# Will this change to a Trainium2 kernel pass its check?

The kernel runs 3 model parts in a row (tinystar, lstm, stablelm) on the 8 cores of one Trainium2 chip. It is written with Tile and Bass and kept as a source tree under src/, which a build step joins into one file. The check builds it, runs it in the instruction-level simulator with the race detector on, and compares the outputs with a reference. The source before the change passes.

## The change

~~~diff
--- a/src/duet.py
+++ b/src/duet.py
@@ -56,14 +56,13 @@
         low, high = (0, 1), (2, 3)
         return (
             (self.second_drive, self.pump(3), self.drive(1, low), self.turn(4)),
-            (self.drive(1, high), self.own_inputs, self.columns, self.pump(3), self.drive(2, low), self.turn(2)),
-            (self.product(0), self.first_rows, self.pump(2), self.drive(2, high), self.turned_rows(0), self.turn(4)),
+            (self.drive(1, high), self.own_inputs, self.columns, self.pump(3), self.drive(2, low), self.turn(2), self.decode.prepare),
+            (self.product(0), self.drive(2, (2,)), self.first_rows, self.pump(2), self.drive(2, (3,)), self.turned_rows(0), self.turn(4)),
             (self.statistics, self.pump(3), self.drive(3, (0, 1, 2)), self.turn(2)),
-            (self.own_columns, self.pump(3), self.qkv(0), self.drive(3, (3,))),
-            (self.pump(3), self.qkv(1), self.product(1), self.rotate),
-            (self.queries, self.decode.prepare, self.scores(0), self.pump(3), self.turned_rows(1), self.scores(1), self.rows(0, 1),
-             self.weigh(0), self.weigh(1)),
-            (self.pump(4), self.scores(2), self.scores(3), self.rows(2, 3), self.spread(0), self.spread(1), self.weigh(2), self.weigh(3),
+            (self.own_columns, self.pump(2), self.qkv(0), self.drive(3, (3,))),
+            (self.pump(2), self.qkv(1), self.product(1), self.rotate),
+            (self.queries, self.scores(0), self.pump(3), self.turned_rows(1), self.scores(1), self.rows(0, 1), self.weigh(0), self.weigh(1)),
+            (self.pump(6), self.scores(2), self.scores(3), self.rows(2, 3), self.spread(0), self.spread(1), self.weigh(2), self.weigh(3),
              self.qkv(2), self.mixed(0), self.mixed(1), self.spread(2), self.spread(3), self.product(2)),
         )
     def sends(self):
@@ -111,13 +110,13 @@
             d.new_weights(s, 0)
             d.finish(s, 0)
             d.mix(s, 2)
+            self.turned_rows(2)(s)
             d.mix(s, 3)
+            self.product(3)(s)
             d.new_weights(s, 1)
             d.take(s, 2)
             d.take(s, 3)
             d.finish(s, 1)
-            self.turned_rows(2)(s)
-            self.product(3)(s)
             self.turned_rows(3)(s)
             s.sp.wait(s.dve, s.dve.n)
 
--- a/src/lstm/project.py
+++ b/src/lstm/project.py
@@ -1,6 +1,6 @@
 import concourse.bass as bass
 from src.common import moves
-from src.common.types import P, Alu
+from src.common.types import P, Act
 from src.lstm.config import AHEAD, FT, KT, PER, SEQS
 def own_columns(s, c, p, lane):
     for i, n in enumerate(AHEAD):
@@ -13,18 +13,18 @@
     ps = arena.bank(bank)[:, 0:2 * SEQS]
     s.claim(s.pe, bank)
     for k in range(KT):
-        last = nc.tensor.matmul(ps, lhsT=p.w_own[:, k, :], rhs=p.state[i][:, :, k, :], start=k == 0, stop=k == KT - 1)
-    s.dve.wait(s.pe, s.pe.mark(last))
-    s.claim(s.dve, "yt read")
-    by_core = lambda t: t.rearrange("p (r b) -> p r b", r=8)
+        nc.tensor.matmul(ps, lhsT=p.w_own[:, k, :], rhs=p.state[i][:, :, k, :], start=k == 0, stop=False)
+    last = nc.tensor.matmul(ps, lhsT=c.ident[:], rhs=p.xown[:, 2 * i:2 * i + 2, :], start=False, stop=True)
+    s.act.wait(s.pe, s.pe.mark(last))
+    s.claim(s.act, "yt read")
     for t in range(2):
-        out, x = p.yt[:, t, :].rearrange("p (b r) -> p r b", r=8), by_core(p.xown[:, 2 * i + t, :])
-        last = nc.vector.scalar_tensor_tensor(out, by_core(ps[:, t * SEQS:(t + 1) * SEQS]), p.b_own[:, 0:1], x, Alu.add, Alu.add)
-    n = s.dve.mark(last)
-    s.give(bank, s.dve)
-    s.give("yt", s.dve, n)
-    s.done(s.pe, p.w_own, p.state[i], arena.pairs[bank // 2])
-    s.done(s.dve, p.yt, p.b_own, p.xown, arena.pairs[bank // 2])
+        out, src = p.yt[:, t, :].rearrange("p (b r) -> p r b", r=8), ps[:, t * SEQS:(t + 1) * SEQS].rearrange("p (r b) -> p r b", r=8)
+        last = nc.scalar.activation(out, src, Act.Identity, bias=p.b_own[:, 0:1])
+    n = s.act.mark(last)
+    s.give(bank, s.act)
+    s.give("yt", s.act, n)
+    s.done(s.pe, p.w_own, p.state[i], p.xown, c.ident, arena.pairs[bank // 2])
+    s.done(s.act, p.yt, p.b_own, arena.pairs[bank // 2])
 def turned(s, arena, c, p, i, bank):
     ps = arena.bank16(bank)[0:SEQS, 0:2 * P]
     s.claim(s.pe, bank, "yt")
--- a/src/stablelm/attend.py
+++ b/src/stablelm/attend.py
@@ -13,10 +13,9 @@
         for other, n in self.counts.get((s, *key), ()):
             lane.wait(other, n)
     def prepare(self, s):
-        for px in self.p.px:
-            s.dve.mark(self.nc.vector.memset(px[:], 0.0))
-        self.note(s, s.dve, "cleared")
-        s.done(s.dve, *self.p.px)
+        for t in (self.p.qx, *self.p.px):
+            s.dve.mark(self.nc.vector.memset(t[:], 0.0))
+        s.done(s.dve, self.p.qx, *self.p.px)
     def scores(self, s, g):
         nc, p, bank = self.nc, self.p, SCORES[g]
         s.claim(s.pe, bank)
@@ -77,7 +76,6 @@
         src = p.back[:, g, :].rearrange("p (r s b) -> p r s b", r=2, s=2)
         out = p.px[g][:].rearrange("p r (h s) b -> p h r s b", s=2)
         s.act.wait(s.dve, s.dve.n)
-        self.follow(s, s.act, "cleared")
         for h in range(HEADS):
             rows = slice(h * PER, (h + 1) * PER)
             moves.copy(s, s.dve if h < 2 else s.act, out[rows, h], src[rows])
--- a/src/stablelm/heads.py
+++ b/src/stablelm/heads.py
@@ -74,14 +74,13 @@
     s.done(s.dve, p.conv, p.place, p.stat)
     return k
 def spread(s, arena, c, p, decode):
-    cleared = s.dve.mark(s.lanes.nc.vector.memset(p.qx[:], 0.0))
     ps = arena.bank16(6)[:, 0:2 * P]
     s.claim(s.pe, 6)
     n = moves.turn(s, c, ps, [p.qd[:, t::2] for t in range(2)])
     for h, lane in enumerate((s.dve, s.act, s.dve, s.act)):
         rows = slice(h * PER, (h + 1) * PER)
         src = ps[rows].rearrange("p (t b) -> p t b", b=BATCH)
-        s.give(6, lane, moves.copy_after(s, lane, p.qx[rows, :, h, :], src, (s.pe, n), (s.dve, cleared)))
+        s.give(6, lane, moves.copy_after(s, lane, p.qx[rows, :, h, :], src, (s.pe, n)))
         decode.note(s, lane, "queries")
         s.done(lane, p.qx, arena.pairs[3])
     s.claim(s.pe, 7)
~~~

## Review

The diff reorders Duet's drive, prepare, turned_rows and product calls, moves product's yt write from DVE to ACT, and drops the "cleared" wait. How does src/duet.py order these stages?

~~~text
$ cat -n src/duet.py | sed -n '1,80p'
1	from src.common import norm
2	from src.common.order import Section
3	from src.common.types import Act
4	from src.common.warm import warm
5	from src.lstm import cell, project, start, steps
6	from src.stablelm import attend, heads, load, output
7	class Duet:
8	    def __init__(self, lanes, arena, c, ls, sl, keys, stream, exchange, ins, vectors):
9	        self.lanes, self.arena, self.c, self.ls, self.sl, self.stream, self.exchange = lanes, arena, c, ls, sl, stream, exchange
10	        self.keys, self.decode = keys, attend.Decode(lanes.nc, arena, c, sl)
11	        self.own, self.vectors, self.ins = lanes.dma(), vectors, ins
12	    def turn(self, n):
13	        return lambda s: self.keys.turn(s, n)
14	    def pump(self, n):
15	        return lambda s: self.stream.pump(s, n)
16	    def drive(self, i, quarters, step=(0, 1)):
17	        return lambda s: cell.drive(s, self.arena, self.c, self.ls, i, quarters, step)
18	    def second_drive(self, s):
19	        self.drive(0, range(4), (1,))(s)
20	    def columns(self, s):
21	        load.columns(s, self.arena, self.c, self.sl, 4)
22	    def warm(self, n):
23	        def piece(s):
24	            warm(s, self.arena, 5, self.c.ident[:], self.ls.w_back[:, 0, :], n)
25	            s.done(s.pe, self.c.ident)
26	        return piece
27	    def own_inputs(self, s):
28	        project.own_columns(s, self.c, self.ls, s.dve)
29	    def product(self, i):
30	        return lambda s: project.product(s, self.arena, self.c, self.ls, i, 7)
31	    def turned_rows(self, i):
32	        return lambda s: project.turned(s, self.arena, self.c, self.ls, i, 7)
33	    def first_rows(self, s):
34	        project.first_rows(s, self.arena, self.c, self.ls, 6)
35	    def statistics(self, s):
36	        heads.statistics(s, self.sl)
37	    def own_columns(self, s):
38	        load.own_input(s, self.c, self.sl, self.own)
39	    def qkv(self, part):
40	        return lambda s: heads.project(s, self.arena, self.c, self.sl, part)
41	    def rotate(self, s):
42	        heads.rotate(s, self.sl)
43	    def queries(self, s):
44	        heads.spread(s, self.arena, self.c, self.sl, self.decode)
45	    def scores(self, g):
46	        return lambda s: self.decode.scores(s, g)
47	    def rows(self, *groups):
48	        return lambda s: self.decode.rows(s, *groups)
49	    def weigh(self, g):
50	        return lambda s: self.decode.weigh(s, g)
51	    def spread(self, g):
52	        return lambda s: self.decode.spread(s, g)
53	    def mixed(self, g):
54	        return lambda s: self.decode.mix(s, g)
55	    def pieces(self):
56	        low, high = (0, 1), (2, 3)
57	        return (
58	            (self.second_drive, self.pump(3), self.drive(1, low), self.turn(4)),
59	            (self.drive(1, high), self.own_inputs, self.columns, self.pump(3), self.drive(2, low), self.turn(2)),
60	            (self.product(0), self.first_rows, self.pump(2), self.drive(2, high), self.turned_rows(0), self.turn(4)),
61	            (self.statistics, self.pump(3), self.drive(3, (0, 1, 2)), self.turn(2)),
62	            (self.own_columns, self.pump(3), self.qkv(0), self.drive(3, (3,))),
63	            (self.pump(3), self.qkv(1), self.product(1), self.rotate),
64	            (self.queries, self.decode.prepare, self.scores(0), self.pump(3), self.turned_rows(1), self.scores(1), self.rows(0, 1),
65	             self.weigh(0), self.weigh(1)),
66	            (self.pump(4), self.scores(2), self.scores(3), self.rows(2, 3), self.spread(0), self.spread(1), self.weigh(2), self.weigh(3),
67	             self.qkv(2), self.mixed(0), self.mixed(1), self.spread(2), self.spread(3), self.product(2)),
68	        )
69	    def sends(self):
70	        ls, sl, gather = self.ls, self.sl, self.exchange.gather
71	        rows = lambda i: lambda: self.outputs.rows(self.exchange, ls, i)
72	        tokens, store = lambda: self.outputs.tokens(self.exchange, ls), self.outputs
73	        return ((), (), (lambda: gather(sl.x[:], ls.first[:]),), (), (rows(0),), (), (rows(1), lambda: store.store_rows(0)), (tokens,))
74	    def run(self, outputs):
75	        self.outputs = outputs
76	        lanes, arena, c, ls, sl = self.lanes, self.arena, self.c, self.ls, self.sl
77	        start.send_inputs(ls, self.exchange)
78	        with Section(lanes, "start_state") as s:
79	            start.start_state(s, arena, c, ls)
80	            c.table(s, Act.Exp)
~~~

Lines 55-68 place prepare after queries in piece seven before the change; each piece is a tuple of calls taking s, and line 44 hands decode to spread. How does run wrap the pieces in sections, and what surrounds product(3) and turned_rows(2) in the tail?

~~~text
$ cat -n src/duet.py | sed -n '76,135p'
76	        lanes, arena, c, ls, sl = self.lanes, self.arena, self.c, self.ls, self.sl
77	        start.send_inputs(ls, self.exchange)
78	        with Section(lanes, "start_state") as s:
79	            start.start_state(s, arena, c, ls)
80	            c.table(s, Act.Exp)
81	            load.small(s, self.ins, sl, self.vectors)
82	            self.keys.turn(s, 6)
83	        for n, (pieces, sends) in enumerate(zip(self.pieces(), self.sends())):
84	            steps.run(lanes, arena, c, ls, n, self.exchange, pieces, sends)
85	            if n == 3:
86	                norm.power(lanes, c, sl, self.exchange.cc.last_trigger)
87	                with Section(lanes, "centre") as s:
88	                    heads.turned(s, arena, c, sl)
89	        self.mix()
90	        for half in range(2):
91	            self.exchange.gather(sl.mixall[half][:].rearrange("p r u b -> p r (u b)"), sl.mixt[half][:].rearrange("p u b -> p (u b)"))
92	        for i in range(2, 4):
93	            outputs.rows(self.exchange, ls, i)
94	        outputs.store_tokens()
95	        for i in range(1, 4):
96	            outputs.store_rows(i)
97	        with Section(lanes, "warm") as s:
98	            warm(s, arena, 0, self.c.ident[:], sl.w[2][:, 0:2, :], 5)
99	            s.done(s.pe, sl.w[2], self.c.ident)
100	        for half in range(2):
101	            output.run(lanes, arena, sl, half)
102	            rows = slice(half * 64, half * 64 + 64)
103	            self.exchange.to_first(sl.y2all[half][rows], sl.y2[half][rows], lambda r: sl.y2all[half][rows, r, :])
104	        for half in range(2):
105	            outputs.store_last(sl.y2all[half], half)
106	    def mix(self):
107	        d = self.decode
108	        with Section(self.lanes, "mix") as s:
109	            d.take(s, 0)
110	            d.take(s, 1)
111	            d.new_weights(s, 0)
112	            d.finish(s, 0)
113	            d.mix(s, 2)
114	            d.mix(s, 3)
115	            d.new_weights(s, 1)
116	            d.take(s, 2)
117	            d.take(s, 3)
118	            d.finish(s, 1)
119	            self.turned_rows(2)(s)
120	            self.product(3)(s)
121	            self.turned_rows(3)(s)
122	            s.sp.wait(s.dve, s.dve.n)
~~~

Lines 83-88 show one steps.run per piece, and lines 106-122 show the tail as one Section that ends with s.sp waiting on s.dve. How does Decode attend qx and px: who claims, notes and follows?

~~~text
$ cat -n src/stablelm/attend.py | sed -n '1,80p'
1	from src.common import moves
2	from src.common.types import P, Act, Alu, Axis
3	from src.stablelm.config import CHUNK, E, HEADS, OWN, PARTS, PER, SCALE
4	from src.stablelm.heads import regroup
5	SCORES = MIX = (4, 5, 0, 1)
6	class Decode:
7	    def __init__(self, nc, arena, c, p):
8	        self.nc, self.arena, self.c, self.p = nc, arena, c, p
9	        self.counts = {}
10	    def note(self, s, lane, *key):
11	        self.counts.setdefault((s, *key), []).append((lane, lane.n))
12	    def follow(self, s, lane, *key):
13	        for other, n in self.counts.get((s, *key), ()):
14	            lane.wait(other, n)
15	    def prepare(self, s):
16	        for px in self.p.px:
17	            s.dve.mark(self.nc.vector.memset(px[:], 0.0))
18	        self.note(s, s.dve, "cleared")
19	        s.done(s.dve, *self.p.px)
20	    def scores(self, s, g):
21	        nc, p, bank = self.nc, self.p, SCORES[g]
22	        s.claim(s.pe, bank)
23	        ps = self.arena.bank(bank)[:, 0:P].rearrange("p (h b) -> p h b", b=PER)
24	        for keys in p.keys[PARTS * g:PARTS * (g + 1)]:
25	            s.claim(s.pe, ("turned", keys.name))
26	        self.follow(s, s.pe, "queries")
27	        for b in range(g * PER, (g + 1) * PER):
28	            keys = p.keys[b // CHUNK]
29	            for t in range(2):
30	                last = nc.tensor.matmul(ps[:, :, b % PER], lhsT=keys[:, b % CHUNK, :, t], rhs=p.qx[:, t, :, b], start=b % PER + t == 0,
31	                                        stop=b % PER + t == PER, skip_group_check=True)
32	        s.pe.mark(last)
33	        self.note(s, s.pe, "scored", g)
34	        for keys in p.keys[PARTS * g:PARTS * (g + 1)]:
35	            s.give(keys.name, s.pe)
36	        s.done(s.pe, p.qx, self.arena.pairs[bank // 2], *p.keys[PARTS * g:PARTS * (g + 1)])
37	    def turned_scores(self, g):
38	        return self.arena.bank(SCORES[g])[:, P:2 * P]
39	    def rows(self, s, *groups):
40	        p, counts = self.p, []
41	        for g in groups:
42	            self.follow(s, s.act, "scored", g)
43	            counts.append(moves.copy(s, s.act, p.scores[:, g, :], self.arena.bank(SCORES[g])[:, 0:P]))
44	            s.done(s.act, p.scores, self.arena.pairs[SCORES[g] // 2])
45	        for g, n in zip(groups, counts):
46	            s.pe.wait(s.act, n)
47	            s.pe.mark(self.nc.tensor.transpose(self.turned_scores(g), p.scores[:, g, :], self.c.ident32[:]))
48	            self.note(s, s.pe, "rows", g)
49	            s.done(s.pe, p.scores, self.arena.pairs[SCORES[g] // 2], self.c.ident32)
50	    def weigh(self, s, g):
51	        nc, p, pair = self.nc, self.p, self.arena.pairs[SCORES[g] // 2]
52	        col = lambda i: p.stat[:, i, g:g + 1]
53	        self.follow(s, s.dve, "rows", g)
54	        s.dve.mark(nc.vector.reduce_max(col(1), self.turned_scores(g), axis=Axis.X))
55	        s.dve.wait_self()
56	        n = s.dve.mark(nc.vector.tensor_scalar(col(1), col(1), col(0), -SCALE, Alu.max, Alu.mult))
57	        s.act.wait(s.dve, n)
58	        s.act.mark(nc.scalar.activation(p.weights[:, g, :], self.turned_scores(g), Act.Exp, bias=col(1), scale=SCALE, accum_out=col(3)))
59	        s.act.mark(nc.scalar.activation(col(2), col(0), Act.Exp, bias=col(1), scale=SCALE))
60	        s.give(SCORES[g], s.act)
61	        self.note(s, s.act, "weighed", g)
62	        s.done(s.dve, p.stat, pair)
63	        s.done(s.act, p.stat, p.weights, pair)
64	    def spread(self, s, g):
65	        nc, p = self.nc, self.p
66	        col = lambda i: p.stat[:, i, g:g + 1]
67	        self.follow(s, s.dve, "weighed", g)
68	        s.dve.mark(nc.vector.tensor_tensor(col(4), col(3), col(2), Alu.add))
69	        s.dve.wait_self()
70	        s.dve.mark(nc.vector.reciprocal(col(4), col(4)))
71	        s.dve.wait_self()
72	        s.dve.mark(nc.vector.tensor_scalar(p.weights[:, g, :], p.weights[:, g, :], col(4), None, Alu.mult))
73	        s.dve.mark(nc.vector.tensor_tensor(col(5), col(2), col(4), Alu.mult))
74	        s.dve.wait_self()
75	        s.dve.mark(nc.vector.transpose(p.back[:, g, :], p.weights[:, g, :]))
76	        s.dve.wait_self()
77	        src = p.back[:, g, :].rearrange("p (r s b) -> p r s b", r=2, s=2)
78	        out = p.px[g][:].rearrange("p r (h s) b -> p h r s b", s=2)
79	        s.act.wait(s.dve, s.dve.n)
80	        self.follow(s, s.act, "cleared")
~~~

The diff adds the qx clear to prepare, which clears px already, calls prepare earlier, and moves turned_rows(2) to just after mix(2) and product(3) to just after mix(3). Which banks and engines do spread, mix, take, new_weights and finish claim and give in src/stablelm/attend.py after line 80?

~~~text
$ cat -n src/stablelm/attend.py | sed -n '80,150p'
80	        self.follow(s, s.act, "cleared")
81	        for h in range(HEADS):
82	            rows = slice(h * PER, (h + 1) * PER)
83	            moves.copy(s, s.dve if h < 2 else s.act, out[rows, h], src[rows])
84	        for lane in (s.act, s.dve):
85	            self.note(s, lane, "spread", g)
86	            s.done(lane, p.stat, p.weights, p.back, p.px[g])
87	    def mix(self, s, g):
88	        nc, p, bank = self.nc, self.p, MIX[g]
89	        s.claim(s.pe, bank)
90	        self.follow(s, s.pe, "spread", g)
91	        ps = self.arena.bank(bank)[:, 0:8 * PER]
92	        for b in range(g * PER, (g + 1) * PER):
93	            values, at = p.values[b // CHUNK], b % PER * 8
94	            s.arrived(s.pe, values)
95	            for pair in range(2):
96	                last = nc.tensor.matmul(ps[:, at:at + 8], lhsT=values[:, b % CHUNK, pair * P:(pair + 1) * P], rhs=p.px[g][:, pair, :, b % PER],
97	                                        start=at == 0 and pair == 0, stop=b % PER == PER - 1 and pair == 1, skip_group_check=True)
98	        s.pe.mark(last)
99	        self.note(s, s.pe, "mixed", g)
100	        s.done(s.pe, p.px[g], self.arena.pairs[bank // 2], *p.values[PARTS * g:PARTS * (g + 1)])
101	    def take(self, s, g):
102	        p, pair = self.p, self.arena.pairs[MIX[g] // 2]
103	        src = self.arena.bank(MIX[g])[:, 0:8 * PER].rearrange("p (b h s) -> p s h b", h=HEADS, s=2)
104	        for t, lane in enumerate((s.act, s.dve)):
105	            rows = slice(t * E, (t + 1) * E)
106	            self.follow(s, lane, "mixed", g)
107	            moves.copy(s, lane, p.m1[rows, :, g * PER:(g + 1) * PER], src[rows, t])
108	            self.note(s, lane, "taken", g)
109	            s.give(MIX[g], lane)
110	            s.done(lane, p.m1, pair)
111	    def new_weights(self, s, half):
112	        rows = slice(half * 64, half * 64 + 64)
113	        for g in (2 * half, 2 * half + 1):
114	            self.follow(s, s.dve, "spread", g)
115	        s.dve.wait_self()
116	        s.claim(s.pe, 6)
117	        s.give(6, s.dve, regroup(s, self.p, self.arena.bank(6), self.p.stat[:, 5, :], self.p.stat[:, 6, :], half, rows))
118	    def finish(self, s, half):
119	        nc, p = self.nc, self.p
120	        rows = slice(half * 64, half * 64 + 64)
121	        for g in (2 * half, 2 * half + 1):
122	            self.follow(s, s.pe, "taken", g)
123	        s.claim(s.pe, 2 + half)
124	        ps = self.arena.bank(2 + half)[rows, 0:OWN]
125	        for h in range(HEADS):
126	            last = nc.tensor.matmul(ps[:, h * E:(h + 1) * E], lhsT=p.m1[:, h, rows], rhs=p.stack[:], start=h == 0, stop=h == 3, skip_group_check=True)
127	        n = s.pe.mark(last)
128	        heads = lambda t: t.rearrange("p (h e) -> p h e", e=E)
129	        new = heads(p.qkv[rows, 2 * OWN:])
130	        s.claim(s.dve, "qkv")
131	        s.dve.wait_self()
132	        s.dve.mark(nc.vector.tensor_tensor(heads(p.mix32[rows, :]), new, p.stat[rows, 6, :].unsqueeze(2).to_broadcast([64, HEADS, E]), Alu.mult))
133	        s.dve.wait_self()
134	        s.dve.wait(s.pe, n)
135	        n = s.dve.mark(nc.vector.tensor_tensor(p.mixb[rows, :], p.mix32[rows, :], ps, Alu.add))
136	        s.claim(s.pe, 7)
137	        s.pe.wait(s.dve, n)
138	        out = self.arena.bank16(7)[:, 0:P]
139	        n = moves.turn(s, self.c, out, [p.mixb[rows, u * P:(u + 1) * P] for u in range(2)], rows)
140	        s.give(7, s.dve, moves.copy_after(s, s.dve, p.mixt[half][:].rearrange("p u b -> p (u b)"), out, (s.pe, n)))
141	        s.done(s.pe, p.m1, p.stack, p.mixb, self.c.ident, self.arena.pairs[1], self.arena.pairs[3])
142	        s.hand(s.dve, p.mixt[half])
143	        s.done(s.dve, p.mix32, p.mixb, p.stat, p.qkv, self.arena.pairs[1], self.arena.pairs[3])
~~~

Lines 10-14 key note and follow by section, and lines 79-86 show spread making ACT wait on s.dve.n and follow "cleared" before its copies; qx has no such follow in scores beyond queries. How do claim, give, done, mark and wait in src/common/order.py, imported at duet line 2, order sections?

~~~text
$ cat -n src/common/order.py | sed -n '1,80p'
1	class Lane:
2	    def __init__(self, engine, sem):
3	        self.engine, self.sem, self.n, self.seen = engine, sem, 0, {}
4	    def mark(self, inst, by=1):
5	        inst.then_inc(self.sem, by)
6	        self.n += by
7	        return self.n
8	    def wait(self, other, n):
9	        if n > self.seen.get(other, 0):
10	            self.engine.wait_ge(other.sem, n)
11	            self.seen[other] = n
12	    def wait_self(self):
13	        self.wait(self, self.n)
14	class Lanes:
15	    def __init__(self, tc, dmas):
16	        nc = tc.nc
17	        self.tc, self.nc = tc, nc
18	        self.spare = [tc.alloc_semaphore(f"dma{i}") for i in range(dmas)]
19	        self.pe = Lane(nc.tensor, tc.alloc_semaphore("lane_pe"))
20	        self.act = Lane(nc.scalar, tc.alloc_semaphore("lane_act"))
21	        self.dve = Lane(nc.vector, tc.alloc_semaphore("lane_dve"))
22	        self.pool = Lane(nc.gpsimd, tc.alloc_semaphore("lane_pool"))
23	        self.sp = Lane(nc.sync, None)
24	        self.dmas = []
25	    def dma(self):
26	        lane = Lane(None, self.spare.pop(0))
27	        self.dmas.append(lane)
28	        return lane
29	class Section:
30	    def __init__(self, lanes, name):
31	        self.lanes, self.name, self.keys, self.credits, self.arrivals = lanes, name, {}, {}, {}
32	        self.ends, self.hands, self.banks = {}, [], {}
33	        self.pe, self.act, self.dve, self.pool, self.sp = lanes.pe, lanes.act, lanes.dve, lanes.pool, lanes.sp
34	    def _all(self):
35	        return [self.pe, self.act, self.dve, self.pool, self.sp, *self.lanes.dmas]
36	    def __enter__(self):
37	        for lane in self._all():
38	            lane.n, lane.seen = 0, {}
39	        self.guard = self.lanes.tc.tile_critical(name=self.name, done=self.keys)
40	        self.guard.__enter__()
41	        return self
42	    def done(self, lane, *tensors):
43	        self.banks.update({(lane, t.name): (lane.n, t) for t in tensors if t.name.startswith("banks")})
44	        self.ends.setdefault(lane, {}).update((t.name, t) for t in tensors if not t.name.startswith("banks"))
45	    def hand(self, lane, *tensors, skip=0):
46	        self.hands.append((lane, lane.n + skip, tensors))
47	    def alone(self, c, lane, *tensors):
48	        self.hand(lane, *tensors)
49	        lane.mark(lane.engine.copy(c.spark[:], c.minus_half[:]) if lane is self.act else lane.engine.engine_nop())
50	    def early(self, lane, *tensors):
51	        lane.engine.clobber_nop([lane.engine.lower_ap(t[:]) for t in tensors])
52	    def give(self, what, lane, n=None):
53	        self.credits.setdefault(what, []).append((lane, lane.n if n is None else n))
54	    def claim(self, lane, *what):
55	        for one in what:
56	            for other, n in self.credits.pop(one, ()):
57	                lane.wait(other, n)
58	    def arrived(self, lane, tensor):
59	        for dma, n in self.arrivals.get(tensor.name, ()):
60	            lane.wait(dma, n)
61	    def load(self, lane, out, in_, *tensors, engine=None, run=None):
62	        cap = {"max_dma_last_dim": run} if run else {}
63	        n = lane.mark((engine or self.lanes.nc.sync).dma_start(out=out, in_=in_, **cap), 16)
64	        if tensors:
65	            self.done(lane, *tensors)
66	        return n
67	    def __exit__(self, *args):
68	        if args[0] is None:
69	            for (lane, _), (n, bank) in self.banks.items():
70	                self.keys.setdefault((lane.sem, n), []).append(bank[:])
71	            for lane, n, tensors in self.hands:
72	                self.keys.setdefault((lane.sem, min(n, lane.n)), []).extend(t[:] for t in tensors)
73	            for lane in self._all():
74	                if lane.n:
75	                    self.keys.setdefault((lane.sem, lane.n), []).extend(t[:] for t in self.ends.get(lane, {}).values())
76	        return self.guard.__exit__(*args)
~~~

Lines 36-60 show counts restarting per Section, claim popping its credits, and end keys per lane and tensor. The diff moves product's yt writer to ACT and reads xown on PE. Which lane writes xown in own_columns, and which lanes read yt and give bank 7 in src/lstm/project.py?

~~~text
$ cat -n src/lstm/project.py | sed -n '1,75p'
1	import concourse.bass as bass
2	from src.common import moves
3	from src.common.types import P, Alu
4	from src.lstm.config import AHEAD, FT, KT, PER, SEQS
5	def own_columns(s, c, p, lane):
6	    for i, n in enumerate(AHEAD):
7	        src = p.xt[i][:].rearrange("p r (n f b) -> p n f r b", f=FT, b=PER)[:, :, bass.ds(c.pid % FT, 1)]
8	        out = p.xown[:, i:i + n, :].rearrange("p n (f r b) -> p n f r b", f=1, r=8)
9	        lane.mark((s.lanes.nc.scalar.copy if lane is s.act else s.lanes.nc.vector.tensor_copy)(out, src))
10	    s.done(lane, p.xown, *p.xt)
11	def product(s, arena, c, p, i, bank):
12	    nc = s.lanes.nc
13	    ps = arena.bank(bank)[:, 0:2 * SEQS]
14	    s.claim(s.pe, bank)
15	    for k in range(KT):
16	        last = nc.tensor.matmul(ps, lhsT=p.w_own[:, k, :], rhs=p.state[i][:, :, k, :], start=k == 0, stop=k == KT - 1)
17	    s.dve.wait(s.pe, s.pe.mark(last))
18	    s.claim(s.dve, "yt read")
19	    by_core = lambda t: t.rearrange("p (r b) -> p r b", r=8)
20	    for t in range(2):
21	        out, x = p.yt[:, t, :].rearrange("p (b r) -> p r b", r=8), by_core(p.xown[:, 2 * i + t, :])
22	        last = nc.vector.scalar_tensor_tensor(out, by_core(ps[:, t * SEQS:(t + 1) * SEQS]), p.b_own[:, 0:1], x, Alu.add, Alu.add)
23	    n = s.dve.mark(last)
24	    s.give(bank, s.dve)
25	    s.give("yt", s.dve, n)
26	    s.done(s.pe, p.w_own, p.state[i], arena.pairs[bank // 2])
27	    s.done(s.dve, p.yt, p.b_own, p.xown, arena.pairs[bank // 2])
28	def turned(s, arena, c, p, i, bank):
29	    ps = arena.bank16(bank)[0:SEQS, 0:2 * P]
30	    s.claim(s.pe, bank, "yt")
31	    n = moves.turn(s, c, ps, [p.yt[:, t, :] for t in range(2)])
32	    s.give("yt read", s.pe, n)
33	    s.give(bank, s.act, moves.copy_after(s, s.act, p.y1[i][:].rearrange("p t u -> p (t u)"), ps, (s.pe, n)))
34	    s.done(s.pe, p.yt, c.ident, arena.pairs[bank // 2])
35	    s.hand(s.act, p.y1[i])
36	    s.done(s.act, arena.pairs[bank // 2])
37	def first_rows(s, arena, c, p, bank):
38	    ps = arena.bank16(bank)[:, 0:P]
39	    s.claim(s.pe, bank, "yt")
40	    n = moves.turn(s, c, ps, [p.yt[:].rearrange("p t b -> p (t b)")[:, 0:P]])
41	    s.give(bank, s.dve, moves.copy_after(s, s.dve, p.first[:], ps, (s.pe, n)))
42	    s.done(s.pe, p.yt)
43	    s.hand(s.dve, p.first)
~~~

Lines 5-43 show own_columns writing xown on the passed lane, turned and first_rows reading yt on PE, and turned giving bank 7 on ACT. qx and px are now live from piece two. Where are qx, px, xown, w_own, yt and ident allocated, with what dtype and offset?

~~~text
$ grep -rnE '\b(qx|px|xown|w_own|yt|y1|ident|b_own)\b' src
src/duet.py:24:            warm(s, self.arena, 5, self.c.ident[:], self.ls.w_back[:, 0, :], n)
src/duet.py:25:            s.done(s.pe, self.c.ident)
src/duet.py:98:            warm(s, arena, 0, self.c.ident[:], sl.w[2][:, 0:2, :], 5)
src/duet.py:99:            s.done(s.pe, sl.w[2], self.c.ident)
src/outputs.py:8:        self.y1 = [nc.dram_tensor(f"y1all{i}", [SEQS, 8, 2 * P], BF16) for i in range(STEPS // 2)]
src/outputs.py:10:        return [self.y0[:, :, :], *(t[:, :, :] for t in self.y1)]
src/outputs.py:14:        exchange.to_first(self.y1[i][:, :, :], ls.y1[i][:].rearrange("b t u -> b (t u)"), lambda r: self.y1[i][:, r, :])
src/outputs.py:22:            self.nc.sync.dma_start(out=rows, in_=self.y1[i][:, :, k * P:(k + 1) * P], cond=self.pid < 1)
src/tinystar/start.py:41:        warm(s, arena, 0, c.ident[E:P, :], p.qt[E:P, 0, :], 8)
src/tinystar/start.py:49:        s.done(s.pe, arena.pairs[2], c.ident)
src/tinystar/start.py:58:        s.done(s.pe, p.mask, c.ident)
src/tinystar/start.py:64:        s.done(s.pe, arena.pairs[2], c.ident)
src/tinystar/project.py:59:        s.done(s.pe, p.xn, c.ident)
src/tinystar/project.py:62:        warm(s, arena, 1, c.ident[:], w[:, 0, 0:512], 7)
src/tinystar/ffn.py:33:    awake = lambda n: warm(s, arena, 0, c.ident[:], rhs, n)
src/tinystar/ffn.py:72:        s.done(s.pe, p.mix, p.rows[l], c.ones, pairs[1], c.ident)
src/tinystar/ffn.py:77:        warm(s, arena, 0, c.ident[:], ups[0][:, 0, 0:512], 4)
src/tinystar/ffn.py:82:        s.done(s.pe, p.xn, c.ident, pairs[3], ups[0])
src/tinystar/ffn.py:100:        warm(s, arena, 0, c.ident[:], downs[1][:, 0, 0:512], 4)
src/tinystar/ffn.py:101:        ends = [s.pe.mark(lanes.nc.tensor.matmul(arena.bank(2 + h)[:, 0:part.stop - part.start], lhsT=c.ident[:], rhs=p.partx[:, part], start=False,
src/tinystar/ffn.py:110:        s.done(s.pe, p.hid, p.partx, p.rows[l], pairs[1], c.ident, c.ones)
src/tinystar/attend.py:45:        self.scored[g, m] = s.pe.mark(nc.tensor.matmul(out[:, (tiles - 2) * P:tiles * P], lhsT=self.c.ident[:], rhs=p.mask[:], start=False, stop=True))
src/tinystar/attend.py:61:            last = nc.tensor.matmul(ps[:, m * P:(m + 1) * P], lhsT=p.top[:, 4 * g + m:4 * g + m + 1], rhs=self.c.ident[:], start=m == tiles[0],
src/tinystar/attend.py:76:        last = nc.tensor.matmul(ps[:, :, 0:P], lhsT=self.c.ident[:], rhs=mask, start=False, stop=True, skip_group_check=True)
src/tinystar/attend.py:111:        out, ident = ps.rearrange("p (h m i) -> p m h i", h=PER, i=ROWS), self.c.ident[:].rearrange("p (h i) -> p h i", i=ROWS)
src/tinystar/attend.py:115:            last = nc.tensor.transpose(out[:, m], p.quotient[:, m, :], ident)
src/tinystar/attend.py:125:        s.done(s.pe, p.qt, p.kt, p.kvall[self.l], p.vrow, p.vt, p.top, p.mask, p.maskt, p.quotient, self.c.ident, *p.pt, b01, b23, b45, b67)
src/tinystar/attend.py:138:        warm(s, arena, 4, c.ident[:], p.qt[:, 0, :], 2)
src/tinystar/attend.py:166:        warm(s, arena, 0, c.ident[:], p.qt[:, 0, :], 3)
src/tinystar/load.py:35:    k = s.pe.mark(nc.tensor.transpose(ps, p.vrows[l][:], c.ident[0:n, 0:n]))
src/schedule.py:31:    w_back, w_in, h0a, h0b, c0, b_row, b_in, w_own = lstm_load.loads(ins, c, ls)
src/schedule.py:35:    return [*first, *second[:3], w_back, w_in, h0a, h0b, b_in, w_own, *second[3:], c0, b_row, *keys[:12], *w_q, *w_k, *keys[12:],
src/common/moves.py:6:        last = s.lanes.nc.tensor.transpose(out[0:cols, at:at + n], t, c.ident[rows, rows])
src/common/consts.py:8:        self.ident = region.take("ident", [P, P], BF16)
src/common/consts.py:28:            s.dve.mark(nc.vector.tensor_copy(self.ident[:], ident32[:]))
src/common/consts.py:30:            s.done(s.dve, self.ident, self.ones, self.minus_half, ident32)
src/lstm/start.py:16:    s.done(s.pe, p.y0, c.ident, arena.pairs[3])
src/lstm/start.py:31:    nc.tensor.transpose(ps[:, 0:SEQS], p.c0[:], c.ident[0:SEQS, 0:SEQS])
src/lstm/start.py:32:    n = s.pe.mark(nc.tensor.transpose(ps[:, SEQS:SEQS + 1], p.b_row[:], c.ident[0:1, 0:1]))
src/lstm/start.py:34:    moves.copy(s, s.act, p.b_own[:], ps[:, SEQS:SEQS + 1])
(94 lines in all)
~~~

The list stopped before the plans; consts line 8 gives ident as BF16, lstm/start line 34 writes b_own by a copy. The allocation lines of qx, px, xown, yt remain open. Which offsets, regions and dtypes do the take calls in src/stablelm and src/lstm give them?

~~~text
$ grep -rnE 'self\.(qx|px|xown|w_own|yt|b_own|state|qd|scores|xt)\b.*=|take\("(qx|px|xown|yt)|def (follow|take|split|after)|^class .*(Region|Plan|Arena|Tiles)|over\(|"(qx|px)' src
src/tinystar/plan.py:4:class Plan:
src/schedule.py:27:        load.over(sl.keys[i])
src/schedule.py:30:            load.over(slots[slot])
src/schedule.py:34:            load.over(slots[slot])
src/common/arena.py:12:class Region:
src/common/arena.py:15:    def take(self, name, shape, dtype):
src/common/arena.py:23:class Arena:
src/common/stream.py:3:def split(out, in_, n):
src/common/stream.py:8:    def over(self, *tensors):
src/common/stream.py:26:    def take(self):
src/lstm/plan.py:3:class Plan:
src/lstm/plan.py:5:        src = self.xt[0] if n == 0 else self.xt[1]
src/lstm/plan.py:9:        self.xt = [early.take(f"ls_xt{i}", [P, 8, n * FT * PER], BF16) for i, n in enumerate(AHEAD)]
src/lstm/plan.py:11:        self.state = [act.take(f"ls_state{i}", [P, 2, KT, SEQS], BF16) for i in range(4)]
src/lstm/plan.py:14:        self.xown = arena.place("ls_xown", [P, STEPS, SEQS], BF16, h0t)
src/lstm/plan.py:21:        self.yt = act.take("ls_yt", [P, 2, SEQS], BF16)
src/lstm/plan.py:25:        self.w_own = const.take("ls_w_own", [P, KT, P], BF16)
src/lstm/plan.py:27:        self.b_own = const.take("ls_b_own", [P, 1], F32)
src/stablelm/plan.py:5:class Plan:
src/stablelm/plan.py:26:        self.xown = early.take("sl_xown", [P, OWN], BF16)
src/stablelm/plan.py:35:        self.qd = early.take("sl_qd", [P, OWN], BF16)
src/stablelm/plan.py:36:        self.qx = early.take("sl_qx", [P, 2, HEADS, BATCH], BF16)
src/stablelm/plan.py:42:        self.scores = dead.take("sl_scores", [P, GROUPS, P], F32)
src/stablelm/plan.py:45:        self.px = [dead.take(f"sl_px{g}", [P, 2, 8, PER], BF16) for g in range(GROUPS)]
src/stablelm/attend.py:12:    def follow(self, s, lane, *key):
src/stablelm/attend.py:101:    def take(self, s, g):
~~~

Line 36 takes sl_qx from early and line 45 takes sl_px from dead; lstm/plan line 14 places ls_xown as BF16 at h0t, and line 25 shows w_own BF16. What lies at the offsets of early and dead in src/stablelm/plan.py, and which tiles follow one another there?

~~~text
$ cat -n src/stablelm/plan.py | sed -n '1,62p'
1	from src.common.types import BF16, F32, P
2	from src.stablelm.config import BATCH, CHUNK, GROUPS, HALF, HEADS, KT, OWN, PER, ROT, RUN
3	KB = 1024
4	VALUES = (("ring", 45 * KB), ("ring", 18 * KB), ("ring", 27 * KB), ("ring", 36 * KB), ("raw", 0), ("ring", 0), ("keys", 0), ("keys", 8 * KB))
5	class Plan:
6	    def __init__(self, arena):
7	        const = arena.region("const", skip=14 * KB + 512)
8	        self.rows = const.take("sl_rows", [2 * KT, P], BF16)
9	        self.vec = const.take("sl_vec", [P, 2 * KT], F32)
10	        self.bias = const.take("sl_bias", [P, 3 * OWN], BF16)
11	        self.cs16 = const.take("sl_cs16", [P, 4, ROT], BF16)
12	        self.cs = const.take("sl_cs", [P, 4, ROT], F32)
13	        self.stack = const.take("sl_stack", [P, OWN // HEADS], BF16)
14	        self.place = const.take("sl_place", [P, PER], F32)
15	        self.quarter = const.take("sl_quarter", [P, GROUPS], F32)
16	        self.w = [arena.region("ring", skip=skip * KB).take(f"sl_w{n}", [P, KT, OWN], BF16) for n, skip in (("q", 0), ("k", 9), ("v", 54))]
17	        self.w_o = arena.region("ring", skip=9 * KB).take("sl_w_o", [P, KT, OWN], BF16)
18	        keys = arena.region("keys")
19	        self.keys = [keys.take(f"sl_k{i}", [P, CHUNK, P, 2], BF16) for i in range(BATCH // CHUNK)]
20	        keys = arena.region("keys", skip=P)
21	        self.raw = [keys.take(f"sl_raw{i}", [P, CHUNK, RUN], BF16) for i in range(BATCH // CHUNK)]
22	        places = [(name, skip + at) for name, skip in VALUES for at in (0, 4 * KB)]
23	        self.values = [arena.region(name, skip=skip).take(f"sl_v{i}", [P, CHUNK, RUN], BF16) for i, (name, skip) in enumerate(places)]
24	        early = arena.region("act")
25	        self.x = early.take("sl_x", [P, 8, P], BF16)
26	        self.xown = early.take("sl_xown", [P, OWN], BF16)
27	        self.st = early.take("sl_st", [P, 2, 6], F32)
28	        self.mv = early.take("sl_mv", [P, 2], F32)
29	        self.rstd = early.take("sl_rstd", [P, 1], F32)
30	        self.stat = early.take("sl_stat", [P, 8, GROUPS], F32)
31	        self.ht = arena.region("act", skip=26112).take("sl_ht", [P, KT, P], BF16)
32	        early = arena.region("act", skip=26112 + 4 * KB)
33	        self.qkv = early.take("sl_qkv", [P, 3 * OWN], F32)
34	        self.rot = early.take("sl_rot", [P, 2, 8 * 2 * ROT], F32)
35	        self.qd = early.take("sl_qd", [P, OWN], BF16)
36	        self.qx = early.take("sl_qx", [P, 2, HEADS, BATCH], BF16)
37	        assert early.at <= arena.region("act", skip=36 * KB).at
38	        late = arena.region("act", skip=8 * KB)
39	        self.y2all = [late.take(f"sl_y2all{i}", [P, 8, OWN], BF16) for i in range(2)]
40	        self.xn = arena.region("act", skip=43904).take("sl_xn", [P, HALF], BF16)
41	        dead = arena.region("const", skip=2 * KB)
42	        self.scores = dead.take("sl_scores", [P, GROUPS, P], F32)
43	        self.back = dead.take("sl_back", [P, GROUPS, P], BF16)
44	        self.weights = dead.take("sl_weights", [P, GROUPS, P], BF16)
45	        self.px = [dead.take(f"sl_px{g}", [P, 2, 8, PER], BF16) for g in range(GROUPS)]
46	        self.conv = dead.take("sl_conv", [P, 2, P], F32)
47	        assert dead.at <= arena.region("const", skip=11 * KB).at
48	        late = arena.region("act", skip=16 * KB)
49	        self.m1 = late.take("sl_m1", [P, HEADS, P], BF16)
50	        self.mix32 = late.take("sl_mix32", [P, OWN], F32)
51	        self.mixb = late.take("sl_mixb", [P, OWN], BF16)
52	        self.mixt = [late.take(f"sl_mixt{i}", [P, 2, P // 2], BF16) for i in range(2)]
53	        self.y2 = [late.take(f"sl_y2{i}", [P, OWN], BF16) for i in range(2)]
54	        late = arena.region("act", skip=3 * KB)
55	        self.mixall = [late.take(f"sl_mixall{i}", [P, 8, 2, P // 2], BF16) for i in range(2)]
~~~

Plan lines 41-46 place px after scores, back and weights from const skip 2 KB; lines 32-37 place qx after qkv, rot and qd from act skip 26112 plus 4 KB, ending by 36 KB. Which LSTM tiles occupy those same bytes of const and act in src/lstm/plan.py?

~~~text
$ cat -n src/lstm/plan.py | sed -n '1,50p'
1	from src.common.types import BF16, F32, P
2	from src.lstm.config import AHEAD, FT, HID, KT, PER, SEQS, STEPS
3	class Plan:
4	    def inputs(self, n, k):
5	        src = self.xt[0] if n == 0 else self.xt[1]
6	        return src[:].rearrange("p r (n f b) -> p n f r b", f=FT, b=PER)[:, max(n - 1, 0), k]
7	    def __init__(self, arena):
8	        early = arena.region("act", skip=3072)
9	        self.xt = [early.take(f"ls_xt{i}", [P, 8, n * FT * PER], BF16) for i, n in enumerate(AHEAD)]
10	        act = arena.region("act", skip=12 * 1024)
11	        self.state = [act.take(f"ls_state{i}", [P, 2, KT, SEQS], BF16) for i in range(4)]
12	        h0t = act.at
13	        self.h0t = act.take("ls_h0t", [P, KT, SEQS], BF16)
14	        self.xown = arena.place("ls_xown", [P, STEPS, SEQS], BF16, h0t)
15	        act = arena.region("act", skip=36 * 1024)
16	        self.send = [act.take(f"ls_send{i}", [P, SEQS], BF16) for i in range(2)]
17	        self.cell = [act.take(f"ls_cell{i}", [P, SEQS], F32) for i in range(2)]
18	        self.gate = act.take("ls_gate", [P, 4, SEQS], F32)
19	        self.prod = act.take("ls_prod", [P, 2, SEQS], F32)
20	        self.xsend = act.take("ls_xsend", [P, STEPS, FT, PER], BF16)
21	        self.yt = act.take("ls_yt", [P, 2, SEQS], BF16)
22	        self.y1 = [act.take(f"ls_y1{i}", [SEQS, 2, P], BF16) for i in range(4)]
23	        self.y0 = arena.region("act", skip=46080).take("y0", [P, FT * P], BF16)
24	        const = arena.region("const", skip=11 * 1024)
25	        self.w_own = const.take("ls_w_own", [P, KT, P], BF16)
26	        self.b_in = const.take("ls_b_in", [P, 4 * P], BF16)
27	        self.b_own = const.take("ls_b_own", [P, 1], F32)
28	        raw = arena.region("raw")
29	        self.w_in = raw.take("ls_w_in", [P, KT, 4 * P], BF16)
30	        self.w_back = raw.take("ls_w_back", [P, KT, 4 * P], BF16)
31	        keys = arena.region("keys", skip=60 * 1024 + P)
32	        self.h0 = [keys.take(f"ls_h0{i}", [SEQS, HID // 2], BF16) for i in range(2)]
33	        late = arena.region("ring", skip=62 * 1024)
34	        self.c0 = late.take("ls_c0", [SEQS, P], BF16)
35	        self.b_row = late.take("ls_b_row", [1, P], BF16)
36	        self.first = late.take("ls_first", [P, P], BF16)
~~~

The LSTM act tiles through h0t resume at 36 KB, clear of the qx placement, and w_own starts at 11 KB const, clear of px. Which other tiles take act or const bytes, and what does src/schedule.py list for pump, whose counts the diff shifts from pieces five and six to piece eight?

~~~text
$ grep -rnE 'region\("(act|const)"|\.place\(|over\(|second|slots|\*w_|\*values|\.run\(|Duet\(' src
src/duet.py:18:    def second_drive(self, s):
src/duet.py:58:            (self.second_drive, self.pump(3), self.drive(1, low), self.turn(4)),
src/duet.py:84:            steps.run(lanes, arena, c, ls, n, self.exchange, pieces, sends)
src/duet.py:101:            output.run(lanes, arena, sl, half)
src/tinystar/layers.py:4:    gap = start.run(lanes, arena, c, p, stream, ins, vectors, (*p.rows, *rows))
src/tinystar/layers.py:6:        project.run(lanes, arena, c, p, l, stream, (1, 0)[l])
src/tinystar/layers.py:10:        attend.run(lanes, arena, c, p, l, stream, (13, 14)[l])
src/tinystar/layers.py:12:            start.second_vectors(lanes, arena, c, p)
src/tinystar/layers.py:15:            ffn.run(lanes, arena, c, p, l, stream, exchange, (1, 2, 1))
src/tinystar/layers.py:17:            ffn.run(lanes, arena, c, p, l, stream, exchange, (2, 2, 0), y, tail, lambda s: keys.turn(s, 14))
src/tinystar/start.py:31:    gap = arena.region("act", skip=36 * 1024).take("gap", [P, 2 * P], F32)
src/tinystar/start.py:59:def second_vectors(lanes, arena, c, p):
src/tinystar/project.py:60:        w = p.slots.take()
src/tinystar/project.py:63:        p.slots.free(s, w)
src/tinystar/plan.py:6:        act = arena.region("act")
src/tinystar/plan.py:11:        act = arena.region("act", skip=12 * 1024)
src/tinystar/plan.py:28:        self.htx = [arena.place(f"ts_htx{l}", [P, KT, P], BF16, at) for l, at in enumerate(wkv)]
src/tinystar/plan.py:29:        self.part, self.partx = (arena.place(f"ts_{name}", [P, D], BF16, pt + at) for name, at in (("part", 0), ("partx", 2048)))
src/tinystar/plan.py:34:        self.tokens = arena.region("act", skip=37 * 1024).take("ts_tokens", [P, D], BF16)
src/tinystar/plan.py:35:        const = arena.region("const", skip=2048)
src/tinystar/plan.py:37:        late = arena.region("act", skip=43904)
src/tinystar/plan.py:46:        self.slots = Slots([ring.take(f"ts_w{i}", [P, 6, D], BF16) for i in range(7)])
src/tinystar/ffn.py:51:            p.slots.free(s, weights[g - 1])
src/tinystar/ffn.py:67:        w_o = p.slots.take()
src/tinystar/ffn.py:70:        p.slots.free(s, w_o)
src/tinystar/ffn.py:74:    ups, downs = ([p.slots.take() for _ in range(BLOCKS)] for _ in range(2))
src/tinystar/ffn.py:108:        p.slots.free(s, *downs)
src/tinystar/load.py:51:    loads = [p.slots.load(view("tinystar_w_q"), LONG), p.slots.halves(w_o[0], w_o[1], LONG if l else RUN)]
src/tinystar/load.py:53:    return loads + [p.slots.load(up[:, :, b * D:(b + 1) * D], run) for b in range(BLOCKS)] + [p.slots.load(down[b], run) for b in range(BLOCKS)]
src/schedule.py:21:    first, second = tinystar_load.loads(ins, ts, 0), tinystar_load.loads(ins, ts, 1)
src/schedule.py:25:    slots = ts.slots.tensors
src/schedule.py:27:        load.over(sl.keys[i])
src/schedule.py:30:            load.over(slots[slot])
src/schedule.py:32:    for slot, loads in ((0, w_q), (1, w_k), (6, (c0, *w_v))):
src/schedule.py:34:            load.over(slots[slot])
src/schedule.py:35:    return [*first, *second[:3], w_back, w_in, h0a, h0b, b_in, w_own, *second[3:], c0, b_row, *keys[:12], *w_q, *w_k, *keys[12:],
src/schedule.py:36:            *values[:8], *w_v, *values[8:], *w_o]
src/schedule.py:51:        tinystar.run(lanes, arena, c, ts, stream, exchange, ins, vectors, (ls.b_in, sl.bias), ls.y0, hand_over, keys)
src/schedule.py:52:        Duet(lanes, arena, c, ls, sl, keys, stream, exchange, ins, vectors).run(outputs)
src/common/arena.py:22:        return self.arena.place(name, shape, dtype, at)
(59 lines in all)
~~~

Schedule lines 35-36 list values[:8], w_v, values[8:] and w_o last; tinystar/plan lines 6-37 take act and const, and schedule lines 51-52 run it before Duet. pump(6) is now the largest count in pieces(). Which semaphores do six loads of one section use in src/common/stream.py, and when does pump wait?

~~~text
$ cat -n src/common/stream.py | sed -n '1,75p'
1	RING = 10
2	RUN, LONG = 512, 1536
3	def split(out, in_, n):
4	    return [(out[:, i:i + n], in_[:, i:i + n]) for i in range(0, out.shape[1], n)]
5	class Load:
6	    def __init__(self, tensor, *copies, run=None):
7	        self.tensor, self.copies, self.names, self.run = tensor, copies, [tensor.name], run
8	    def over(self, *tensors):
9	        self.names += [t.name for t in tensors]
10	        return self
11	class Slots:
12	    def __init__(self, tensors):
13	        self.tensors, self.put, self.got = tensors, 0, 0
14	    def free(self, s, *tensors):
15	        s.hand(s.pe, *tensors)
16	        for t in tensors:
17	            s.give(t.name, s.pe)
18	    def load(self, view, run=RUN):
19	        self.put += 1
20	        t = self.tensors[(self.put - 1) % len(self.tensors)]
21	        return Load(t, *split(t[:], view, 1 if run == RUN else 2), run=run)
22	    def halves(self, low, high, run=RUN):
23	        load, n = self.load(low), 1 if run == RUN else 2
24	        half = load.tensor.shape[0] // 2
25	        return Load(load.tensor, *split(load.tensor[0:half], low, n), *split(load.tensor[half:], high, n), run=run)
26	    def take(self):
27	        self.got += 1
28	        return self.tensors[(self.got - 1) % len(self.tensors)]
29	class Stream:
30	    def __init__(self, lanes):
31	        self.lanes = lanes
32	        self.rings = [lanes.dma() for i in range(RING)]
33	        self.loads, self.sent = [], 0
34	    def add(self, loads):
35	        self.loads += loads
36	    def pump(self, s, n=1):
37	        for load in self.loads[self.sent:self.sent + n]:
38	            lane = self.rings[self.sent % RING]
39	            s.sp.wait(lane, lane.n)
40	            s.claim(s.sp, *load.names)
41	            for out, in_ in load.copies:
42	                s.load(lane, out, in_, run=load.run)
43	            s.hand(lane, load.tensor)
44	            s.arrivals.setdefault(load.tensor.name, []).append((lane, lane.n))
45	            self.sent += 1
~~~

Lines 30-45 show ten rings, each load on the next ring, with SP waiting for that ring's last count and the claimed names before issue; six loads therefore take six different semaphores. Cell.drive, steps.run and tinystar's exact extents were not read and stay open. Does the changed kernel pass the check?

## Verdict

1. The change clears qx and px in piece two, moves product's yt write to ACT with xown added on PE, splits drive(2), shifts pumps and moves turned_rows(2) and product(3) forward.
2. Clears: stablelm/plan 32-47 puts qx after qd below 36 KB of act and px in const below 11 KB. lstm/plan 15 and 24 resume at those limits. The "cleared" key carries the section (attend 10-14), and prepare and spread were already in different sections (duet 64-66), so that follow did nothing; done keys (order 69-75) likely order the clears.
3. Bank 7 and yt: the mix order is finish(0), turned(2), product(3), finish(1), turned(3). Each claims the credit of the one before (project 14-33, attend 136-140); product now gives bank and yt from ACT, and ACT claims "yt read". Each wait names an earlier count, so no cycle appears here.
4. The identity product: ident and xown are both BF16 (consts 8, lstm/plan 14), and xown has the column order the old add used.
5. Pumps: both versions total 24. Stream 1-45 gives successive loads ten rings and waits on each ring's count, so pump(6) repeats no semaphore in one call.
6. Open: the split of drive(2), whose banks were not read, and ACT's order in steps.run. Lines 61-62 already split drive(3), which makes failure unlikely. The heaviest risk, px and qx overwritten before use, finds no overlapping LSTM tile.

Forecast: passes.

## The check

~~~text
tile_stack_tinystar_lstm_stablelm.py: 35 modules, 1680 lines
Relative error of output 0 in the simulator: 4.565e-03
Relative error of output 1 in the simulator: 4.891e-03
Relative error of output 2 in the simulator: 5.973e-03
1 passed
~~~

## What the pass rests on

The check passed with three relative errors below 0.006. Product gives "yt" at ACT's count, and first_rows claims "yt" with bank 6, so bank 7's credit cannot stand in there. Does drive(2, (2,)), emitted between them in piece three, make PE wait on ACT?

~~~text
$ grep -rnE 'def |claim|wait|give|follow' src/lstm/cell.py
3:def gate(arena, i, t, q, n=1):
6:def fold(s, p):
10:def drive(s, arena, c, p, i, quarters, steps=(0, 1)):
12:    s.claim(s.pe, ("gates", i % 2))
23:def back(s, arena, p, i, t, state):
32:    s.give(p.w_back.name, s.pe)
34:def advance(s, arena, p, i, t, most, ready):
38:    s.act.wait(s.pe, most)
41:    s.dve.wait(s.act, half)
43:    s.dve.wait(s.act, tan)
45:    s.dve.wait_self()
47:    s.act.wait(s.pe, ready)
49:    s.give(("gates", i % 2), s.act, out)
51:    s.act.wait(s.dve, n)
53:    s.dve.wait_self()
55:    s.dve.wait(s.act, out)
57:    s.dve.wait(s.act, n)
58:    s.dve.wait_self()
~~~

Product's ACT count reaches PE in first_rows through the "yt" credit alone, unless steps.run adds PE waits of its own. Which waits, claims and gives does src/lstm/steps.py emit around the pieces, before and after product(0), and in which order does it run them?

~~~text
$ grep -rnE . src/lstm/steps.py
1:from src.common.order import Section
2:from src.common.warm import warm
3:from src.lstm import cell
4:def run(lanes, arena, c, p, n, exchange, pieces, after):
5:    i, t = divmod(n, 2)
6:    with Section(lanes, f"step{n}") as s:
7:        s.early(s.pe, arena.pairs[i % 2])
8:        if n == 0:
9:            state = p.h0t
10:            cell.back(s, arena, p, 0, 0, state)
11:            warm(s, arena, 4, c.ident[:], p.w_back[:, 0, :], 8)
12:            s.done(s.pe, c.ident)
13:            cell.drive(s, arena, c, p, 0, (0, 1, 2), (0,))
14:            most = s.pe.n
15:            cell.drive(s, arena, c, p, 0, (3,), (0,))
16:            ready = s.pe.n
17:            s.done(s.pe, state)
18:        else:
19:            state = p.state[(n - 1) // 2]
20:            most, ready = cell.back(s, arena, p, i, t, state[:, (n - 1) % 2])
21:            s.hand(s.pe, state)
22:        cell.advance(s, arena, p, i, t, most, ready)
23:        s.sp.wait(s.dve, s.dve.n)
24:        for piece in pieces:
25:            piece(s)
26:    exchange.gather(p.state[i][:, t], p.send[t][:])
27:    for piece in after:
28:        piece()
~~~

Drive claims only ("gates", i % 2) on PE; advance in step 2 gives ("gates", 1), while drive(2) asks for ("gates", 0), so neither steps.run nor cell.drive makes PE wait for product(0)'s ACT count before first_rows. Does withdrawing product's "yt" credit leave the ACT write and PE read of yt unordered?

The give of "yt" in product hands PE the ACT count of the two activations that write yt. In step 2, first_rows claims bank 6 and "yt", whereas product's other credit is under bank 7, so of these two credits only "yt" brings that count to PE before its transpose of yt. Drive(2) lies between them and claims gates 0, which has no credit in that section. Without the give, PE should transpose yt while ACT may still write it, a data race in step 2.

~~~diff
--- a/src/lstm/project.py
+++ b/src/lstm/project.py
@@ -22,7 +22,6 @@
         last = nc.scalar.activation(out, src, Act.Identity, bias=p.b_own[:, 0:1])
     n = s.act.mark(last)
     s.give(bank, s.act)
-    s.give("yt", s.act, n)
     s.done(s.pe, p.w_own, p.state[i], p.xown, c.ident, arena.pairs[bank // 2])
     s.done(s.act, p.yt, p.b_own, arena.pairs[bank // 2])
 def turned(s, arena, c, p, i, bank):
~~~

Data race: the race detector likely reports a RaceCondition on ls_yt between an ACT activation of product(0) and the PE transpose of first_rows in step 2; the build should succeed.

~~~text
tile_stack_tinystar_lstm_stablelm.py: 35 modules, 1679 lines
E   concourse.bass_interp.WorkerRaceCondition: Worker process crashed during simulation: 1 (exit code 1), 2 (exit code 1), 3 (exit code 1), 4 (exit code 1), 5 (exit code 1), 6 (exit code 1), 7 (exit code 1), 8 (exit code 1)
E   Worker 1 raised bass_rust.RaceCondition: Single-core race (core 0)
E   READ(timed_kernel/ls_yt_158) without proper synchronization with prior op WRITE(timed_kernel/ls_yt_158) which is Activation instruction #170, but this READ is only synchronized with Activation instructions through #165.
E   Prior Instruction I-3164 : ACT Activation wait:S[lane_pe]>=212 out=[dt.bfloat16@timed_kernel/ls_yt_158_set:[[192, 128], [1, 8], [8, 12]]] in=[dt.float32@banks67_set+512:[[1024, 128], [1, 96]], dt.float32@timed_kernel/ls_b_own_166_set:[[1, 128], [1, 1]], 1, 0] func=ActivationFunctionType.Identity  layer=timed_kernel
E   Current Instruction I-3180 :  PE Matmult out=[dt.bfloat16@banks67_set:[[2048, 128], [1, 128]]] in=[dt.bfloat16@timed_kernel/ident_265_set:[[128, 128], [1, 128]], dt.bfloat16@timed_kernel/ls_yt_158_set:[[192, 128], [1, 128]]] start_tensor_calc=True stop_tensor_calc=True is_transpose=True tile_size=(128, 128) tile_position=(0, 0)  update:S[lane_pe]++1 layer=timed_kernel
E   Prior WRITE AP: PhysicalAccessPattern(ap=[[192, 128], [1, 8], [8, 12]], offset=0, dtype=dt.bfloat16, dynamic_ap_info=None, memref='timed_kernel/ls_yt_158', memsetref='timed_kernel/ls_yt_158_set', shape_register=None, bass_ap=None)
E   Current READ AP: PhysicalAccessPattern(ap=[[192, 128], [1, 128]], offset=0, dtype=dt.bfloat16, dynamic_ap_info=None, memref='timed_kernel/ls_yt_158', memsetref='timed_kernel/ls_yt_158_set', shape_register=None, bass_ap=None)
E   Shadow view of prior WRITE:1191
E   Shadow view of current READ:1194
E   Prior Instruction Traceback:
E     File "test_sim_stack_tinystar_lstm_stablelm.py", line 1161, in test_tile_stack_tinystar_lstm_stablelm
E       _rtest()
E     File "test_sim_stack_tinystar_lstm_stablelm.py", line 867, in test_tile_stack_tinystar_lstm_stablelm
E       _ret = tile_stack_tinystar_lstm_stablelm_kernel(tc, ins, outs)
E     File "src/main.py:10, in tile_stack_tinystar_lstm_stablelm_kernel
E       schedule__run(tc, ins, outs)
E     File "src/schedule.py:52, in schedule__run
E       duet__Duet(lanes, arena, c, ls, sl, keys, stream, exchange, ins, vectors).run(outputs)
E     File "src/duet.py:83, in run
E       lstm_steps__run(lanes, arena, c, ls, n, self.exchange, pieces, sends)
E     File "src/lstm/steps.py:25, in lstm_steps__run
E       piece(s)
E     File "src/duet.py:30, in <lambda>
E       return lambda s: lstm_project__product(s, self.arena, self.c, self.ls, i, 7)
E     File "src/lstm/project.py:22, in lstm_project__product
E       last = nc.scalar.activation(out, src, common_types__Act.Identity, bias=p.b_own[:, 0:1])
E   Current Instruction Traceback:
E     File "test_sim_stack_tinystar_lstm_stablelm.py", line 1161, in test_tile_stack_tinystar_lstm_stablelm
E       _rtest()
E     File "test_sim_stack_tinystar_lstm_stablelm.py", line 867, in test_tile_stack_tinystar_lstm_stablelm
E       _ret = tile_stack_tinystar_lstm_stablelm_kernel(tc, ins, outs)
E     File "src/main.py:10, in tile_stack_tinystar_lstm_stablelm_kernel
E       schedule__run(tc, ins, outs)
E     File "src/schedule.py:52, in schedule__run
E       duet__Duet(lanes, arena, c, ls, sl, keys, stream, exchange, ins, vectors).run(outputs)
E     File "src/duet.py:83, in run
E       lstm_steps__run(lanes, arena, c, ls, n, self.exchange, pieces, sends)
E     File "src/lstm/steps.py:25, in lstm_steps__run
E       piece(s)
E     File "src/duet.py:34, in first_rows
...
E     File "src/common/moves.py:6, in common_moves__turn
E       last = s.lanes.nc.tensor.transpose(out[0:cols, at:at + n], t, c.ident[rows, rows])
E   caused by RuntimeError: in instruction I-3180: OpDebugInfo(OpDebugInfoData { op_name: None, tensorizer_id: None, filename: Some("tile_stack_tinystar_lstm_stablelm.py"), lineno: Some(260), bass_funcname: Some("common_moves__turn"), kernel_name: Some("test_tile_stack_tinystar_lstm_stablelm:timed_kernel"), 
E   (The other workers' errors are in this exception's `raised`, and on stderr.)
1 failed
~~~

## Why

In src/lstm/project.py the changed product writes yt on ACT and gives the "yt" credit at ACT's count. In step 2, first_rows claims bank 6 and "yt" on PE, while product gave its other credit under bank 7. The changed kernel passed. With the "yt" give removed, the race detector raised RaceCondition: first_rows' PE transpose read ls_yt, synchronized with ACT activations only through #165, while the write by product was #170. The runs do not isolate the early clearing of qx and px, the moved pumps, the split drive(2) or the tail's new order; they show that these pass together.

The kernel held where product gave "yt" at the count of the engine that wrote yt, DVE before the change and ACT after, and failed where that give was removed.

Read before the verdict: src/duet.py:1-80, src/duet.py:76-135, src/stablelm/attend.py:1-80, src/stablelm/attend.py:80-150, src/common/order.py:1-80, src/lstm/project.py:1-75, src/stablelm/plan.py:1-62, src/lstm/plan.py:1-50, src/common/stream.py:1-75.
